# Will this change to a Trainium2 kernel pass its check?

The kernel runs 3 model parts in a row (cnx2, whispe, mpt1b) on the 8 cores of one Trainium2 chip. It is written with Tile and Bass and kept as a source tree under src/, which a build step joins into one file. The check builds it, runs it in the instruction-level simulator with the race detector on, and compares the outputs with a reference. The source before the change passes.

## The change

~~~diff
--- a/src/cnx2/conv.py
+++ b/src/cnx2/conv.py
@@ -8,32 +8,34 @@
         cols_ps = b[7][:].bitcast(BF)
         dve.wait(pe.mark(nc.tensor.transpose(cols_ps[:, :72], t["rows1"][:, :], ident[:72, :72])))
         m_cols = dve.mark(nc.vector.tensor_copy(t["cols1"][:, :], cols_ps[:, :72]))
-        m_move = dve.mark(nc.vector.tensor_copy(t["move"][:, :], t["move32"][:, :]))
-        pe.wait(m_move)
+        for lane in (act, pool, dve):
+            lane.wait(m_cols)
+        def diagonals(k):
+            marks = {}
+            for j in range(TAPS):
+                out, tap = t["diag"][:, k * TAPS + j, :], t["cols1"][:, COL_TAPS + j * 8 + k:COL_TAPS + j * 8 + k + 1]
+                if j < 4:
+                    marks[0] = dve.mark(nc.vector.tensor_scalar_mul(out, ident[:], tap))
+                elif j < 6:
+                    marks[1] = act.mark(nc.scalar.activation(out, ident[:], ACT.Copy, scale=tap))
+                else:
+                    marks[2] = pool.mark(nc.gpsimd.tensor_scalar_mul(out, ident[:], tap))
+            return marks.values()
+        m_diag = [diagonals(k) for k in range(2)]
+        pe.wait(dve.mark(nc.vector.tensor_copy(t["move"][:, :], t["move32"][:, :])))
         m_x = []
         for half, bank in ((0, b[0]), (1, b[6])):
-            ps = bank[:].bitcast(BF)
+            ps = bank[:]
             for k in range(4):
                 at = (4 * half + k) * 128
-                m = nc.tensor.transpose(ps[:, k * WINDOW:(k + 1) * WINDOW], t["xw"][:, at:at + 128], t["move"][:, :])
+                m = nc.tensor.matmul(ps[:, k * WINDOW:(k + 1) * WINDOW], t["xw"][:, at:at + 128], t["move"][:, :], start=True, stop=True)
             m = pe.mark(m)
             lane, copy = ((act, nc.scalar.copy), (dve, nc.vector.tensor_copy))[half]
             lane.wait(m)
             m_x.append(lane.mark(copy(xT[half][:].rearrange("p k c -> p (k c)"), ps[:, :4 * WINDOW])))
-        act.wait(m_cols)
-        pool.wait(m_cols)
-        dve.wait(m_cols)
+        m_diag += [diagonals(k) for k in range(2, 8)]
         for k in range(8):
-            marks = [m_x[k // 4]]
-            for j in range(TAPS):
-                out, tap = t["diag"][:, k * TAPS + j, :], t["cols1"][:, COL_TAPS + j * 8 + k:COL_TAPS + j * 8 + k + 1]
-                if j < 4:
-                    m_d = dve.mark(nc.vector.tensor_scalar_mul(out, ident[:], tap))
-                elif j < 6:
-                    m_a = act.mark(nc.scalar.activation(out, ident[:], ACT.Copy, scale=tap))
-                else:
-                    m_p = pool.mark(nc.gpsimd.tensor_scalar_mul(out, ident[:], tap))
-            pe.wait(*marks, m_d, m_a, m_p)
+            pe.wait(m_x[k // 4], *m_diag[k])
             o = b[1 + k // 4][:OWN, (k % 4) * 128:(k % 4 + 1) * 128]
             for j in range(TAPS):
                 m = nc.tensor.matmul(o, xT[k // 4][:, k % 4, j:j + OWN], t["diag"][:, k * TAPS + j, :], start=(j == 0), stop=(j == TAPS - 1))
--- /dev/null
+++ b/src/cnx2/fold.py
@@ -0,0 +1,8 @@
+def fold(g):
+    t, L, nc = g.t, g.lanes, g.nc
+    with L.section("cnx2.fold") as done:
+        for m in range(4):
+            k = L.dve.mark(nc.vector.tensor_mul(t["wdn1"][:, m, :], t["wdn1"][:, m, :], t["ls1"][:]))
+        done(k, t["wdn1"], t["ls1"])
+        done(L.pool.mark(nc.gpsimd.tensor_mul(t["brows"][0:1, :], t["brows"][0:1, :], t["ls1"][0:1, :])), t["brows"], t["ls1"])
+
--- a/src/cnx2/load.py
+++ b/src/cnx2/load.py
@@ -1,8 +1,7 @@
 from concourse import bass
 def window(g):
-    t, pid = g.t, g.pid
-    start = g.nc.s_assert_within(pid * 96 - (pid // 7) * 3 - ((pid + 7) // 8) * 3, 0, 666)
-    return [(t["xw"], [(t["xw"][:, :], g.ins["cnx2_x"][bass.ds(start, 102), :])]),
+    t, pid, x = g.t, g.pid, g.ins["cnx2_x"]
+    return [(t["xw"], [(t["xw"][0:112, :], x[bass.ds(pid * 92, 112), :]), (t["xw"][112:124, :], x[bass.ds(pid * 92 + 112, 12), :])]),
             (t["move32"], [(t["move32"][:, :], g.moves[bass.ds(pid, 1), :, :].rearrange("a i j -> (a i) j"))])]
 def vectors(g):
     t, ins = g.t, g.ins
@@ -11,20 +10,14 @@
         parts.append((t["rows1"][at:at + 8, :], ins[name][:].rearrange("(k c) -> k c", c=128)))
         at += 8
     return [(t["rows1"], parts)]
-def weights(g):
-    t, ins = g.t, g.ins
-    up = ins["cnx2_w_up0"][:, :].rearrange("(k p) n -> p k n", p=128)
-    down = ins["cnx2_w_down0"][:, :].rearrange("(k p) n -> p k n", p=128)
-    return [(t["wup1a"], [(t["wup1a"][:], up[:, 0:4, :])]), (t["wup1b"], [(t["wup1b"][:], up[:, 4:8, :])]), (t["wdn1"], [(t["wdn1"][:], down)])]
+def up_weights(g):
+    t, up = g.t, g.ins["cnx2_w_up0"][:, :].rearrange("(k p) n -> p k n", p=128)
+    return [(t[n], [(t[n][:, k:k + 2, :], up[:, at + k:at + k + 2, :]) for k in (0, 2)]) for n, at in (("wup1a", 0), ("wup1b", 4))]
+def down_weights(g):
+    t, down = g.t, g.ins["cnx2_w_down0"][:, :].rearrange("(k p) n -> p k n", p=128)
+    ls = g.ins["cnx2_ls0"][:].rearrange("(a c) -> a c", a=1).to_broadcast([128, 1024])
+    return [(t["wdn1"], [(t["wdn1"][:, k, :], down[:, k, :]) for k in range(4)]), (t["ls1"], [(t["ls1"][:], ls)])]
 def residual(g):
-    t, x = g.t, g.ins["cnx2_x"]
-    own = x[:, :].rearrange("(t r) c -> t r c", r=128)[:, bass.ds(g.pid * 16, 16), :]
-    ls = g.ins["cnx2_ls0"][:].rearrange("(h c) -> h c", h=2)
-    half = lambda n, h: slice(n * h, n * h + n)
-    col = lambda h: slice(512 * h, 512 * h + 512)
-    groups = []
-    for xr, lsr, rows, ts in (("xr1", "ls1", 64, range(4)), ("xr1B", "ls1B", 32, range(4, 6))):
-        groups.append((t[xr], [(t[xr][rows * h + 16 * (k - ts[0]):rows * h + 16 * (k - ts[0]) + 16, :], own[k, :, col(h)]) for h in range(2) for k in ts]))
-        groups.append((t[lsr], [(t[lsr][half(rows, h), :], ls[h:h + 1, :].to_broadcast([rows, 512])) for h in range(2)]))
-    return groups
+    t, own = g.t, g.ins["cnx2_x"][:, :].rearrange("(t r) c -> t r c", r=128)[:, bass.ds(g.pid * 16, 16), :]
+    return [(t["xr1"], [(t["xr1"][16 * k:16 * k + 16, :], own[k]) for k in range(6)])]
 
--- a/src/cnx2/merge.py
+++ b/src/cnx2/merge.py
@@ -1,19 +1,20 @@
-from src.common.consts import ALU
 def merge(g, rest):
     t, L, nc, b = g.t, g.lanes, g.nc, g.banks
     pe, act, dve, pool = L.all
-    rows, s = (32, "B") if rest else (64, "")
+    rows, at, s, bank = (32, 64, "B", b[7]) if rest else (64, 0, "", b[6])
     arrivals = [(t["yr1c"], k, 4 + k) for k in range(2)] if rest else [(t["yr1" + "ab"[k // 2]], k % 2, k) for k in range(4)]
-    tmp, y, ls, xr, bank = t["t1" + s], t["y0" + s], t["ls1" + s], t["xr1" + s], b[7 if rest else 6]
+    y = t["y0" + s]
     with L.section("cnx2.merge" + s) as done:
-        for h in range(2):
-            out, cols = bank[rows * h:rows * h + rows, :], slice(512 * h, 512 * h + 512)
-            nc.tensor.matmul(out, t["ones"][0:1, :rows], t["brows"][0:1, cols], start=True, stop=False)
-            for n, (yr, k, sel) in enumerate(arrivals):
+        half = [(bank[rows * h:rows * h + rows, :], slice(512 * h, 512 * h + 512)) for h in range(2)]
+        for out, cols in half:
+            nc.tensor.matmul(out, t["ident"][at:at + rows, at:at + rows], t["xr1"][at:at + rows, cols], start=True, stop=False)
+        for out, cols in half:
+            nc.tensor.matmul(out, t["ones"][0:1, :rows], t["brows"][0:1, cols], start=False, stop=False)
+        for n, (yr, k, sel) in enumerate(arrivals):
+            for out, cols in half:
                 mm = nc.tensor.matmul(out, t["sel"][:, sel, :rows], yr[:, k, cols], start=False, stop=(n == len(arrivals) - 1))
         m = pe.mark(mm)
-        done(m, bank, t["ones"], t["brows"], t["sel"], *{id(a): a for a, _, _ in arrivals}.values())
-        dve.wait(m)
-        dve.wait(dve.mark(nc.vector.tensor_tensor(tmp[:], bank[:2 * rows, :], ls[:], ALU.mult)))
-        done(dve.mark(nc.vector.tensor_tensor(y[:], tmp[:], xr[:], ALU.add)), bank, tmp, ls, xr, y)
+        done(m, bank, t["ident"], t["xr1"], t["ones"], t["brows"], t["sel"], *{id(a): a for a, _, _ in arrivals}.values())
+        act.wait(m)
+        done(act.mark(nc.scalar.copy(y[:], bank[:2 * rows, :])), bank, y)
 
--- a/src/cnx2/plan.py
+++ b/src/cnx2/plan.py
@@ -1,17 +1,16 @@
 from src.common.consts import BF, F32
 PLAN = {
     "wup1a": ("wa", 0, [128, 4, 512], BF), "wup1b": ("wa", 4096, [128, 4, 512], BF), "wdn1": ("wa", 8192, [128, 4, 1024], BF),
-    "xw": ("hd", 0, [102, 1024], BF), "hid1": ("hd", 2048, [128, 4, 768], BF),
+    "xw": ("hd", 0, [124, 1024], BF), "hid1": ("hd", 2048, [128, 4, 768], BF),
     "diag": ("d", 0, [128, 56, 128], BF),
     "yp1a": ("d", 0, [128, 2, 1024], BF), "yp1b": ("d", 4096, [128, 2, 1024], BF), "yp1c": ("d", 8192, [128, 2, 1024], BF),
     "h1a": ("h1", 0, [128, 8, 4, 96], BF), "h1b": ("h1", 6144, [128, 8, 4, 96], BF),
     "yr1a": ("yr", 0, [128, 2, 1024], BF), "yr1b": ("yr", 4096, [128, 2, 1024], BF), "yr1c": ("yr", 8192, [128, 2, 1024], BF),
     "xT0": ("s1", 0, [128, 4, 102], BF), "xT1": ("s1", 832, [128, 4, 102], BF), "z1": ("s1", 1664, [96, 1024], BF),
     "hs1a": ("s1", 3712, [128, 4, 96], BF), "hs1b": ("s1", 4480, [128, 4, 96], BF),
-    "t1": ("s1", 1664, [128, 512], F32), "t1B": ("s1", 1664, [64, 512], F32),
-    "xr1": ("s1", 5248, [128, 512], BF), "xr1B": ("s1", 6272, [64, 512], BF),
-    "ls1": ("s1", 7296, [128, 512], BF), "ls1B": ("s1", 8320, [64, 512], BF),
-    "rows1": ("s1", 9344, [72, 128], BF), "move": ("s1", 9600, [102, 102], BF), "move32": ("s1", 11040, [102, 102], F32), "junk1": ("s1", 9856, [128, 384], BF),
+    "xr1": ("s1", 5248, [96, 1024], BF), "ls1": ("s1", 7296, [128, 1024], BF),
+    "rows1": ("s1", 9344, [72, 128], BF), "move": ("s1", 9600, [124, 102], BF), "move32": ("s1", 11040, [124, 102], F32),
+    "junk1": ("s1", 9856, [128, 384], BF),
     "st1": ("s1", 10624, [96, 2, 6], F32), "mv1": ("s1", 10688, [96, 2], F32), "rs1": ("s1", 10720, [96, 1], F32),
     "nm1": ("s1", 10752, [96, 1], F32), "sq1": ("s1", 10784, [128, 8], F32), "size1": ("s1", 10816, [128, 4], F32),
     "part1": ("s1", 10848, [128, 1], F32), "allp1": ("s1", 10880, [128, 8], F32), "tot1": ("s1", 10912, [128, 4], F32),
--- a/src/common/consts.py
+++ b/src/common/consts.py
@@ -10,42 +10,42 @@
     "ident": ("const", 0, [128, 128], BF), "ident32": ("const", 256, [128, 128], F32), "ones": ("const", 768, [128, 128], BF),
     "mean4096": ("const", 1024, [128, 128], F32), "pairs": ("const", 1536, [128, 2, 128], F32),
     "sel": ("const", 2560, [128, 6, 64], BF), "eps": ("const", 3328, [128, 2], F32),     "selrow": ("const", 3392, [128, 2, 128], BF), "ones32": ("const", 3904, [128, 1], F32), "row32": ("const", 6656, [1, 130], F32),
-    "halves": ("const", 7200, [128, 2, 16], BF),
+    "halves": ("const", 7200, [128, 2, 16], BF), "sign": ("const", 7264, [128, 1], F32), "mod16": ("const", 7296, [128, 16], F32),
     "cols1": ("const", 3936, [128, 72], F32), "cols2": ("const", 4224, [128, 48], F32), "cols3": ("const", 4416, [128, 16], F32),
     "bias3": ("const", 4480, [128, 2], F32), "dist3": ("const", 4512, [128, 1], F32), "slope3": ("const", 4544, [128, 2], BF),
     "brows": ("const", 4576, [97, 1024], BF), "power": ("const", 6624, [128, 2], F32),
 }
 def window_table():
-    r, i, j = np.arange(8)[:, None, None], np.arange(102)[None, :, None], np.arange(102)[None, None, :]
-    start = np.where(r == 0, 0, np.where(r == 7, 666, 96 * r - 3))
-    return (start + i == 96 * r - 3 + j).astype(np.float32)
-def pair_table():
-    p = np.arange(128)
-    same = (p[:, None] % 64 == p[None, :] % 64).astype(np.float32)
-    sign = np.where(p[:, None] < 64, 1.0, -1.0).astype(np.float32)
-    return np.stack([0.5 * same, 0.5 * same * sign], 1)
-def sel_table():
-    p, q = np.arange(128)[:, None, None], np.arange(64)[None, None, :]
-    t = np.arange(6)[None, :, None]
-    return ((p % 16 == q % 16) & (q // 16 == np.where(t < 4, t, t - 4))).astype(np.float32)
-def selrow_table():
-    p, q = np.arange(128)[:, None, None], np.arange(128)[None, None, :]
-    h = np.arange(2)[None, :, None]
-    return ((p % 64 == q % 64) & (p // 64 == h)).astype(np.float32)
-def build(nc, t):
+    r, i, j = np.arange(8)[:, None, None], np.arange(124)[None, :, None], np.arange(102)[None, None, :]
+    return (92 * r + i == 96 * r - 3 + j).astype(np.float32)
+def identities(nc, t):
     make_identity(nc, t["ident"][:])
     nc.vector.memset(t["ones"][:], 1.0)
     nc.vector.memset(t["power"][:, 0:1], -0.5)
     nc.vector.memset(t["power"][:, 1:2], 0.5)
-    nc.vector.memset(t["mean4096"][:], 1.0 / 4096)
-    nc.vector.memset(t["ones32"][:], 1.0)
-    nc.vector.memset(t["halves"][:], 0.0)
+def selections(nc, t):
+    v, ident, pairs, sel, selrow = nc.vector, t["ident"], t["pairs"], t["sel"], t["selrow"]
+    v.memset(t["mean4096"][:], 1.0 / 4096)
+    v.memset(t["ones32"][:], 1.0)
+    v.memset(t["halves"][:], 0.0)
     for h in range(2):
-        nc.vector.memset(t["halves"][:, h, 8 * h:8 * h + 8], 1.0)
-    nc.vector.memset(t["row32"][:, 0:128], 1.0)
-    nc.vector.memset(t["row32"][:, 128:129], 0.0)
-    nc.vector.memset(t["row32"][:, 129:130], 1e-5)
-    nc.vector.tensor_copy(t["ident32"][:], t["ident"][:])
-    for name, table in (("pairs", pair_table()), ("sel", sel_table()), ("selrow", selrow_table())):
-        nc.gpsimd.dma_start(out=t[name][:], in_=nc.inline_tensor(table, name=f"{name}_table")[:])
+        v.memset(t["halves"][:, h, 8 * h:8 * h + 8], 1.0)
+    v.memset(t["row32"][:, 0:128], 1.0)
+    v.memset(t["row32"][:, 128:129], 0.0)
+    v.memset(t["row32"][:, 129:130], 1e-5)
+    v.tensor_copy(t["ident32"][:], ident[:])
+    v.memset(t["sign"][0:64, :], 1.0)
+    v.memset(t["sign"][64:128, :], -1.0)
+    for h in range(2):
+        v.scalar_tensor_tensor(pairs[:, 0, 64 * h:64 * h + 64], ident[:, 0:64], 0.5, ident[:, 64:128], ALU.mult, ALU.add)
+    for h in range(2):
+        v.scalar_tensor_tensor(pairs[:, 0, 64 * h:64 * h + 64], ident[:, 64:128], -0.5, pairs[:, 0, 64 * h:64 * h + 64], ALU.mult, ALU.add)
+    v.tensor_scalar_mul(pairs[:, 1, :], pairs[:, 0, :], t["sign"][:, 0:1])
+    v.memset(selrow[:], 0.0)
+    for h in range(2):
+        v.tensor_scalar(selrow[64 * h:64 * h + 64, h, :], pairs[64 * h:64 * h + 64, 0, :], 2.0, None, ALU.mult)
+    v.memset(sel[:], 0.0)
+    v.reduce_sum(t["mod16"][:], ident[:].rearrange("p (g i) -> p i g", i=16), axis=AX.X)
+    for g in range(6):
+        v.tensor_copy(sel[:, g, 16 * (g % 4):16 * (g % 4) + 16], t["mod16"][:])
 
--- a/src/mpt1b/load.py
+++ b/src/mpt1b/load.py
@@ -2,13 +2,14 @@
 from src.mpt1b.config import CHUNKS, OUT_COLS, PER
 def cache(g, kind):
     src = g.ins[f"mpt1b_{kind.lower()}_past"][:, :, :, :].rearrange("b h s e -> s b h e")
-    return [(g.t[f"{kind}{c}"], [(g.t[f"{kind}{c}"][:], src[:, c * PER:(c + 1) * PER, :, :])]) for c in range(CHUNKS)]
+    half = PER // 2
+    return [(g.t[f"{kind}{c}"], [(g.t[f"{kind}{c}"][:, i:i + half, :, :], src[:, c * PER + i:c * PER + i + half, :, :]) for i in (0, half)]) for c in range(CHUNKS)]
 def weights(g):
     t, ins = g.t, g.ins
-    return [(t[f"w{n}3"], [(t[f"w{n}3"][:], ins[f"mpt1b_w_{n}"][:, :].rearrange("(k p) n -> p k n", p=128))]) for n in "qkv"]
+    return [(t[f"w{n}3"], [(t[f"w{n}3"][:, k:k + 4, :], ins[f"mpt1b_w_{n}"][:, :].rearrange("(k p) n -> p k n", p=128)[:, k:k + 4, :]) for k in range(0, 16, 4)]) for n in "qkv"]
 def out_weights(g):
     src = g.ins["mpt1b_w_o"][:, :].rearrange("(k p) (q c) -> q p k c", p=128, q=2)[:, :, :, bass.ds(g.pid * OUT_COLS, OUT_COLS)]
-    return [(g.t["wo3"], [(g.t["wo3"][:, :, q, :], src[q]) for q in range(2)])]
+    return [(g.t["wo3"], [(g.t["wo3"][:, k:k + 8, q, :], src[q][:, k:k + 8, :]) for k in (0, 8) for q in range(2)])]
 def vectors(g):
     t, ins = g.t, g.ins
     return [(t["rows3"], [(t["rows3"][:], ins["mpt1b_g_a"][:].rearrange("(k c) -> k c", c=128))]),
--- a/src/schedule.py
+++ b/src/schedule.py
@@ -1,6 +1,7 @@
 from src.cnx2 import load as load1
 from src.cnx2.conv import conv
 from src.cnx2.down import down
+from src.cnx2.fold import fold
 from src.cnx2.grn import scale, sizes
 from src.cnx2.merge import merge
 from src.cnx2.norm import norm
@@ -26,26 +27,30 @@
     nc, t, st = g.nc, g.t, g.stream
     st.issue("load.window", load1.window(g))
     st.issue("load.vectors1", load1.vectors(g), queue=nc.scalar)
-    consts.build(nc, t)
-    st.issue("load.weights1", load1.weights(g))
-    st.issue("load.vectors2", load2.vectors(g) + load2.bias_rows(g) + load1.residual(g))
-    st.issue("load.qkv2", load2.attention(g)[:1])
+    consts.identities(nc, t)
+    st.issue("load.up1", load1.up_weights(g))
+    g.K = load3.cache(g, "K")
+    st.issue("load.K", g.K[:4])
 def layer_1(g):
     t, b, st = g.t, g.banks, g.stream
     conv(g)
     norm(g)
+    st.issue("load.small", load2.vectors(g) + load2.bias_rows(g), queue=g.nc.scalar)
+    st.issue("load.down1", load1.down_weights(g))
+    consts.selections(g.nc, t)
+    for c in range(4):
+        flip(g, c, (b[3 + c % 2 * 2], b[4 + c % 2 * 2]))
     columns(g, "2", t["rows2"], config2.N_COLS, b[7], t["cols2"])
-    K = load3.cache(g, "K")
-    st.issue("load.K", K[:6], after=[t["h1b"]])
+    fold(g)
+    st.issue("load.K2", g.K[4:] + load2.qkv_weights(g) + load1.residual(g), after=[t["h1b"]])
     up(g)
     sizes(g)
-    for c in range(2):
-        flip(g, c, (b[4], b[5]))
-    st.issue("load.K2", K[6:] + load2.attention(g)[1:], after=[t["allp1"]])
+    flip(g, 4, (b[3], b[4]))
+    st.issue("load.o2", load2.out_weights(g), after=[t["allp1"]])
     scale(g)
     for c in range(3):
         down(g, c)
-    flip(g, 2, (b[4], b[5]))
+    flip(g, 5, (b[4], b[5]))
     merge(g, False)
 def enter_whispe(g):
     t, b, st = g.t, g.banks, g.stream
@@ -56,7 +61,7 @@
     for c in "ab":
         g.ex.gather(t["h2" + c][:], t["hs2" + c][:], "R p k c -> S p k R c")
     merge(g, True)
-    for c in range(3, 8):
+    for c in range(6, 8):
         flip(g, c, (b[3 + c % 2 * 2], b[4 + c % 2 * 2]))
     st.issue("load.mlp2", load2.mlp(g), after=[t["h2b"]])
     st.issue("load.weights3", load3.vectors(g) + load3.weights(g))
--- a/src/whispe/load.py
+++ b/src/whispe/load.py
@@ -9,12 +9,15 @@
     b, row = g.t["brows"], lambda n: g.ins[n][:].rearrange("(a c) -> a c", a=1)
     return [(b, [(b[0:1, :], row("cnx2_b_down0")), (b[ROW_O:ROW_O + 1, :], row("whispe_b_o")),
                  (b[ROW_DOWN:ROW_DOWN + 1, :], row("whispe_b_down")), (b[ROW_UP:ROW_UP + 1, :512], row("whispe_b_up"))])]
-def attention(g):
+def qkv_weights(g):
     t, ins = g.t, g.ins
-    by_tile = lambda n: ins[n][:, :].rearrange("(k p) n -> p k n", p=128)
-    return [(t["wqkv2"], [(t["wqkv2"][:, i, :, :], by_tile(f"whispe_w_{n}")) for i, n in enumerate("qkv")]), (t["wo2"], [(t["wo2"][:], by_tile("whispe_w_o"))])]
+    return [(t["wqkv2"], [(t["wqkv2"][:, i, :, :], by_tile(ins[f"whispe_w_{n}"])) for i, n in enumerate("qkv")])]
+def out_weights(g):
+    t, src = g.t, by_tile(g.ins["whispe_w_o"])
+    return [(t["wo2"], [(t["wo2"][:, k, :], src[:, k, :]) for k in range(8)])]
 def mlp(g):
-    t, ins = g.t, g.ins
-    by_tile = lambda n: ins[n][:, :].rearrange("(k p) n -> p k n", p=128)
-    return [(t["wup2"], [(t["wup2"][:], by_tile("whispe_w_up"))]), (t["wdn2"], [(t["wdn2"][:], by_tile("whispe_w_down"))])]
+    t, up, down = g.t, by_tile(g.ins["whispe_w_up"]), by_tile(g.ins["whispe_w_down"])
+    return [(t["wup2"], [(t["wup2"][:, k:k + 2, :], up[:, k:k + 2, :]) for k in range(0, 8, 2)]), (t["wdn2"], [(t["wdn2"][:, k, :], down[:, k, :]) for k in range(4)])]
+def by_tile(w):
+    return w[:, :].rearrange("(k p) n -> p k n", p=128)
 
~~~

## Review

Hazards: s1 bytes of move32 and ls1, the late constants, banks of flips 0 to 4. Which plan entries of src/ lie in which region and at which offset, so that the bytes of move32, ls1, xr1, wdn1, hid1, diag and the K tiles can be compared with their neighbours?

~~~text
$ grep -rnE '\("(const|wa|wb|ks|kt|d|h1|hd|yr|s1|s2)",' src
src/mpt1b/plan.py:4:    **{f"K{c}": ("ks", 4096 * c, [128, PER, 2, 128], BF) for c in range(CHUNKS)},
src/mpt1b/plan.py:5:    **{f"V{c}": ("ks", 4096 * c, [128, PER, 2, 128], BF) for c in range(CHUNKS)},
src/mpt1b/plan.py:6:    **{f"KT{c}": ("kt", 4096 * c, [128, PER, 2, 128], BF) for c in range(CHUNKS)},
src/mpt1b/plan.py:7:    "wq3": ("wa", 0, [128, 16, 256], BF), "wk3": ("wa", 8192, [128, 16, 256], BF), "wv3": ("d", 0, [128, 16, 256], BF),
src/mpt1b/plan.py:8:    "wo3": ("yr", 0, [128, 16, 2, 128], BF),
src/mpt1b/plan.py:9:    "rmix3": ("h1", 8192, [128, 8, 128], BF), "ry2": ("hd", 0, [128, 8, 128], F32),
src/mpt1b/plan.py:10:    "z3": ("s1", 0, [128, 512], BF),
src/mpt1b/plan.py:11:    "h3la": ("s1", 1024, [128, 4, 64], BF), "h3lb": ("s1", 1536, [128, 4, 64], BF), "h3ha": ("s1", 2048, [128, 4, 64], BF), "h3hb": ("s1", 2560, [128, 4, 64], BF),
src/mpt1b/plan.py:12:    "qT3": ("s1", 3072, [128, 128], BF), "prod3": ("s1", 3328, [128, 128], F32), "vT3": ("s1", 3840, [128, 128], F32),
src/mpt1b/plan.py:13:    "S3": ("s1", 4352, [128, 128], F32), "T3": ("s1", 4864, [128, 129], F32), "P3": ("s1", 5408, [128, 128], BF),
src/mpt1b/plan.py:14:    "pT3": ("s1", 5664, [128, 128], BF), "D3": ("s1", 5920, [128, 128], BF), "mix3": ("s1", 6176, [128, 128], BF),
src/mpt1b/plan.py:15:    "o3": ("s1", 6432, [128, 128], F32), "y1r": ("s1", 6944, [128, 1024], BF), "y2": ("s1", 8992, [128, 1024], BF),
src/mpt1b/plan.py:16:    "rows3": ("s1", 11264, [16, 128], BF), "mx3": ("s1", 11520, [128, 1], F32), "sm3": ("s1", 11552, [128, 1], F32),
src/cnx2/plan.py:3:    "wup1a": ("wa", 0, [128, 4, 512], BF), "wup1b": ("wa", 4096, [128, 4, 512], BF), "wdn1": ("wa", 8192, [128, 4, 1024], BF),
src/cnx2/plan.py:4:    "xw": ("hd", 0, [102, 1024], BF), "hid1": ("hd", 2048, [128, 4, 768], BF),
src/cnx2/plan.py:5:    "diag": ("d", 0, [128, 56, 128], BF),
src/cnx2/plan.py:6:    "yp1a": ("d", 0, [128, 2, 1024], BF), "yp1b": ("d", 4096, [128, 2, 1024], BF), "yp1c": ("d", 8192, [128, 2, 1024], BF),
src/cnx2/plan.py:7:    "h1a": ("h1", 0, [128, 8, 4, 96], BF), "h1b": ("h1", 6144, [128, 8, 4, 96], BF),
src/cnx2/plan.py:8:    "yr1a": ("yr", 0, [128, 2, 1024], BF), "yr1b": ("yr", 4096, [128, 2, 1024], BF), "yr1c": ("yr", 8192, [128, 2, 1024], BF),
src/cnx2/plan.py:9:    "xT0": ("s1", 0, [128, 4, 102], BF), "xT1": ("s1", 832, [128, 4, 102], BF), "z1": ("s1", 1664, [96, 1024], BF),
src/cnx2/plan.py:10:    "hs1a": ("s1", 3712, [128, 4, 96], BF), "hs1b": ("s1", 4480, [128, 4, 96], BF),
src/cnx2/plan.py:11:    "t1": ("s1", 1664, [128, 512], F32), "t1B": ("s1", 1664, [64, 512], F32),
src/cnx2/plan.py:12:    "xr1": ("s1", 5248, [128, 512], BF), "xr1B": ("s1", 6272, [64, 512], BF),
src/cnx2/plan.py:13:    "ls1": ("s1", 7296, [128, 512], BF), "ls1B": ("s1", 8320, [64, 512], BF),
src/cnx2/plan.py:14:    "rows1": ("s1", 9344, [72, 128], BF), "move": ("s1", 9600, [102, 102], BF), "move32": ("s1", 11040, [102, 102], F32), "junk1": ("s1", 9856, [128, 384], BF),
src/cnx2/plan.py:15:    "st1": ("s1", 10624, [96, 2, 6], F32), "mv1": ("s1", 10688, [96, 2], F32), "rs1": ("s1", 10720, [96, 1], F32),
src/cnx2/plan.py:16:    "nm1": ("s1", 10752, [96, 1], F32), "sq1": ("s1", 10784, [128, 8], F32), "size1": ("s1", 10816, [128, 4], F32),
src/cnx2/plan.py:17:    "part1": ("s1", 10848, [128, 1], F32), "allp1": ("s1", 10880, [128, 8], F32), "tot1": ("s1", 10912, [128, 4], F32),
src/cnx2/plan.py:18:    "inv1": ("s1", 10944, [128, 1], F32), "sc1": ("s1", 10976, [128, 4], F32),
src/cnx2/plan.py:19:    "y0": ("s2", 0, [128, 512], BF), "y0B": ("s2", 1024, [64, 512], BF),
src/common/arena.py:5:    ("const", 8192),
src/common/arena.py:6:    ("wa", 16384),
src/common/arena.py:7:    ("wb", 38912),
src/common/arena.py:8:    ("ks", 32768),
src/common/arena.py:9:    ("kt", 32768),
src/common/arena.py:10:    ("d", 14336),
src/common/arena.py:11:    ("h1", 12288),
src/common/arena.py:12:    ("hd", 8192),
src/common/arena.py:13:    ("yr", 12288),
src/common/arena.py:14:    ("s1", 12544),
(69 lines in all)
~~~

The K tiles have eight separate 4096-byte places, and xr1 (5248 to 7296) ends where ls1 begins; ls1 ends at rows1 (9344). The change moves most constants after conv and norm. Which lines of src/ read pairs, sel, selrow, mean4096, ones32, halves, row32, ident32, eps or power, and does one of them run before consts.selections?

~~~text
$ grep -rnE '"(pairs|sel|selrow|mean4096|ones32|halves|row32|ident32|eps|power|ones)"\]' src
src/mpt1b/mix.py:14:        dve.wait(pe.mark(nc.tensor.matmul(b_d[:, :128], t["ones"][:], t["D3"][:], start=True, stop=True)))
src/mpt1b/mix.py:22:        done(m, *caches, t["pT3"], t["ones"], t["D3"], t["ident"], b_p, b_d, b_m)
src/mpt1b/scores.py:17:        nc.tensor.matmul(b_t[:, PAST:PAST + 1], t["prod3"][:], t["ones32"][:, 0:1], start=True, stop=True)
src/mpt1b/scores.py:19:        m = pe.mark(nc.tensor.transpose(b_t[:, :PAST], S[:], t["ident32"][:]))
src/mpt1b/scores.py:20:        done(m, *caches, t["qT3"], t["prod3"], t["ones32"], t["ident32"], S, b_s, b_t)
src/mpt1b/out.py:7:            m = pe.mark(nc.tensor.matmul(banks[h][:], t["selrow"][:, h, :], t["y1A"][:], start=True, stop=True))
src/mpt1b/out.py:10:        done(m, t["selrow"], t["y1A"], *banks)
src/cnx2/norm.py:13:        m = pool.mark(nc.gpsimd.tensor_tensor(rs[:, :], rs[:, :], t["power"][:OWN, 0:1], ALU.pow))
src/cnx2/norm.py:36:        done((pool, pool.n), rs, t["power"])
src/cnx2/grn.py:10:        dve.wait(pool.mark(nc.gpsimd.tensor_tensor(size[:], tot[:], t["power"][:, 1:2].to_broadcast([128, 4]), ALU.pow)))
src/cnx2/grn.py:12:        done((pool, pool.n), tot, size, t["power"])
src/cnx2/grn.py:19:        m = pe.mark(nc.tensor.matmul(bank[:, 0:8], t["mean4096"][:, :], t["allp1"][:, :], start=True, stop=True))
src/cnx2/grn.py:20:        done(m, t["mean4096"], t["allp1"], bank)
src/cnx2/merge.py:11:            nc.tensor.matmul(out, t["ones"][0:1, :rows], t["brows"][0:1, cols], start=True, stop=False)
src/cnx2/merge.py:13:                mm = nc.tensor.matmul(out, t["sel"][:, sel, :rows], yr[:, k, cols], start=False, stop=(n == len(arrivals) - 1))
src/cnx2/merge.py:15:        done(m, bank, t["ones"], t["brows"], t["sel"], *{id(a): a for a, _, _ in arrivals}.values())
src/common/norm.py:16:        nc.tensor.matmul(bank[:, 0:2], t["pairs"][:, 0, :], mv[:, 0:2], start=True, stop=False)
src/common/norm.py:17:        nc.tensor.matmul(bank[:, 0:2], t["row32"][:, 0:128], t["row32"][:, 128:130], start=False, stop=True)
src/common/norm.py:18:        dve.wait(pe.mark(nc.tensor.matmul(bank[:, 2:3], t["pairs"][:, 1, :], mv[:, 0:1], start=True, stop=True)))
src/common/norm.py:21:        dve.wait(pool.mark(nc.gpsimd.tensor_tensor(rs[:], rs[:], t["power"][:, 0:1], ALU.pow)))
src/common/norm.py:23:        done((pe, pe.n), mv, t["pairs"], t["row32"], bank)
src/common/norm.py:24:        done((pool, pool.n), rs, t["power"])
src/common/consts.py:37:    nc.vector.memset(t["ones"][:], 1.0)
src/common/consts.py:38:    nc.vector.memset(t["power"][:, 0:1], -0.5)
src/common/consts.py:39:    nc.vector.memset(t["power"][:, 1:2], 0.5)
src/common/consts.py:40:    nc.vector.memset(t["mean4096"][:], 1.0 / 4096)
src/common/consts.py:41:    nc.vector.memset(t["ones32"][:], 1.0)
src/common/consts.py:42:    nc.vector.memset(t["halves"][:], 0.0)
src/common/consts.py:44:        nc.vector.memset(t["halves"][:, h, 8 * h:8 * h + 8], 1.0)
src/common/consts.py:45:    nc.vector.memset(t["row32"][:, 0:128], 1.0)
src/common/consts.py:46:    nc.vector.memset(t["row32"][:, 128:129], 0.0)
src/common/consts.py:47:    nc.vector.memset(t["row32"][:, 129:130], 1e-5)
src/common/consts.py:48:    nc.vector.tensor_copy(t["ident32"][:], t["ident"][:])
src/whispe/mlp.py:34:            nc.tensor.matmul(out, t["ones"][ROW_DOWN:ROW_DOWN + 1, :64], t["brows"][ROW_DOWN:ROW_DOWN + 1, cols], start=True, stop=False)
src/whispe/mlp.py:36:                m = nc.tensor.matmul(out, t["sel"][:, k, :], t["yr2" + "ab"[k // 2]][:, k % 2, cols], start=False, stop=(k == 3))
src/whispe/mlp.py:38:        done(m, t["ones"], t["brows"], t["sel"], t["yr2a"], t["yr2b"], bank)
src/whispe/mlp_first.py:9:            nc.tensor.matmul(out, t["brows"][ROW_UP:ROW_UP + 1, cols], t["ones"][ROW_UP:ROW_UP + 1, :64], start=True, stop=False)
src/whispe/mlp_first.py:22:        done((pe, pe.n), t["brows"], t["ones"], t["wup2"], t["hAa"], t["hAb"], t["hidA"], t["wdn2"], b_up, *downs)
src/whispe/mlp_first.py:30:            nc.tensor.matmul(bank[:16, :], t["halves"][ROW_DOWN:ROW_DOWN + 1, h, :], t["brows"][ROW_DOWN:ROW_DOWN + 1, 512 * h:512 * h + 512], start=(h == 0), stop=False)
src/whispe/mlp_first.py:32:            m = nc.tensor.matmul(bank[:16, 256 * c:256 * c + 256], t["sel"][:, 0, :16], t["rypA" + "ab"[c]][:], start=False, stop=(c == 1))
(43 lines in all)
~~~

The printed lines read pairs, sel, selrow, mean4096, ones32, row32, halves and ident32 after selections, while norm.py:13 reads power, which identities still sets. Bytes sign 7264 and mod16 7296 to 7360 stay free. Which pages of docs explain done= and the values a semaphore of a section takes in later sections?

~~~text
$ grep -rnE 'done=|`done`|done table' docs
(library or docs, not printed)
~~~

The search pointed to docs/trainium-docs/programming-models/02-tile.md lines 118 to 160 and says values count from a section's entry. What exactly must done list, and how do sections share a semaphore?

~~~text
$ cat -n docs/trainium-docs/programming-models/02-tile.md | sed -n '114,172p'
(library or docs, not printed)
~~~

02-tile.md line 147 says that the values in done= count from the section's entry, and item 4 at line 171 leaves it to the kernel to order, by a wait or drain inside the body, matmuls that write one PSUM bank from two PE row tiles. The new merge B reads ident and xr1 at rows 64 to 95, then ones at row 0. Where do docs define row tiles?

~~~text
$ grep -rnE '[Rr]ow[ -]?(tile|group)s?|tile_position|row_grp' docs
(library or docs, not printed)
~~~

01-tensor-engine.md lines 431 and 433 derive the tile from the operands' start partitions and say two unordered row tiles in one bank and quadrant collide; 02-psum.md lines 187 and 189 describe collisions. What do the lines of 02-psum.md around 189 say of two matmuls of different row tiles?

~~~text
$ cat -n docs/trainium-docs/memories/02-psum.md | sed -n '180,206p'
(library or docs, not printed)
~~~

02-psum.md line 187 rules out two TensorE writes from different row tiles to one bank at once: the docs name the row tile hazard. Where does lib/concourse check or model it, that is, does a race detector or simulator stub speak of row tiles, strips or matmuls in one bank?

~~~text
$ grep -rnE '[Rr]ow[ _-](tile|group|strip)s?|row_grp|same[ _]bank|psum_collision|PSUM_COLLISION' lib/concourse
(library or docs, not printed)
~~~

The search pointed to lib/concourse/race_detector.pyi lines 47 and 48, which name such matmuls. What does race_detector.pyi say of two row tiles?

~~~text
$ cat -n lib/concourse/race_detector.pyi | sed -n '1,80p'
(library or docs, not printed)
~~~

race_detector.pyi lines 44 to 49 describe PsumBankConflict and count among its cases matmuls of different row tiles that write the same quadrant of a bank. Which matmuls of src/ use partial rows, and does the passing kernel pair disjoint row tiles in one bank?

~~~text
$ grep -rnE 'tensor\.(matmul|transpose)\(|^ROW_|tile_position|\.drain\(' src
src/mpt1b/mix.py:9:        m = pe.mark(nc.tensor.transpose(ps[:, :128], t["P3"][:], t["ident"][:]))
src/mpt1b/mix.py:14:        dve.wait(pe.mark(nc.tensor.matmul(b_d[:, :128], t["ones"][:], t["D3"][:], start=True, stop=True)))
src/mpt1b/mix.py:20:                m = nc.tensor.matmul(b_m[:, c:c + 1], caches[s // PER][:, s % PER, h, :], t["pT3"][:, c:c + 1], start=True, stop=True)
src/mpt1b/cache.py:11:                m = nc.tensor.transpose(ps[:, i * 128:(i + 1) * 128], K[:, b0 + i // 2, i % 2, :], t["ident"][:])
src/mpt1b/scores.py:12:                m = nc.tensor.matmul(b_s[:, c:c + 1], caches[s // PER][:, s % PER, h, :], t["qT3"][:, c:c + 1], start=True, stop=True)
src/mpt1b/scores.py:17:        nc.tensor.matmul(b_t[:, PAST:PAST + 1], t["prod3"][:], t["ones32"][:, 0:1], start=True, stop=True)
src/mpt1b/scores.py:19:        m = pe.mark(nc.tensor.transpose(b_t[:, :PAST], S[:], t["ident32"][:]))
src/mpt1b/qkv.py:17:                m = nc.tensor.transpose(ps[:, j * 128:(j + 1) * 128], t["z3"][:, at:at + 128], t["ident"][:])
src/mpt1b/qkv.py:38:                    m = nc.tensor.matmul(out, w[:, 8 * (x // 8) + tile_of(kk), 128 * h:128 * h + 128], src, start=(x == 0), stop=(x == 15))
src/mpt1b/out.py:7:            m = pe.mark(nc.tensor.matmul(banks[h][:], t["selrow"][:, h, :], t["y1A"][:], start=True, stop=True))
src/mpt1b/out.py:17:                m = nc.tensor.matmul(bank[64 * q:64 * q + 64, :128], t["rmix3"][:, k // 2, (k % 2) * 64:(k % 2) * 64 + 64], t["wo3"][:, k, q, :], start=(k == 0), stop=(k == 15))
src/cnx2/down.py:10:                mm = nc.tensor.matmul(bank[:], hid[:, m, tile * 128:(tile + 1) * 128], w[:, m, h * 512:(h + 1) * 512], start=(m == 0), stop=(m == 3))
src/cnx2/norm.py:23:                m = nc.tensor.transpose(ps[:, k * OWN:(k + 1) * OWN], z[:, (4 * c + k) * 128:(4 * c + k + 1) * 128], t["ident"][:OWN, :OWN])
src/cnx2/grn.py:19:        m = pe.mark(nc.tensor.matmul(bank[:, 0:8], t["mean4096"][:, :], t["allp1"][:, :], start=True, stop=True))
src/cnx2/merge.py:11:            nc.tensor.matmul(out, t["ones"][0:1, :rows], t["brows"][0:1, cols], start=True, stop=False)
src/cnx2/merge.py:13:                mm = nc.tensor.matmul(out, t["sel"][:, sel, :rows], yr[:, k, cols], start=False, stop=(n == len(arrivals) - 1))
src/cnx2/conv.py:9:        dve.wait(pe.mark(nc.tensor.transpose(cols_ps[:, :72], t["rows1"][:, :], ident[:72, :72])))
src/cnx2/conv.py:18:                m = nc.tensor.transpose(ps[:, k * WINDOW:(k + 1) * WINDOW], t["xw"][:, at:at + 128], t["move"][:, :])
src/cnx2/conv.py:39:                m = nc.tensor.matmul(o, xT[k // 4][:, k % 4, j:j + OWN], t["diag"][:, k * TAPS + j, :], start=(j == 0), stop=(j == TAPS - 1))
src/cnx2/up.py:12:                    mm = nc.tensor.matmul(b[i][:, :384], w[:, k, m * 128:(m + 1) * 128], h1[:, 4 * h:4 * h + 4, k, :], start=(part == 0 and k == 0), stop=(part == 1 and k == 3))
src/common/transpose.py:11:                m = nc.tensor.transpose(ps[:, j * 128:(j + 1) * 128], z[:, at:at + 128], t["ident"][:])
src/common/transpose.py:28:        m = pe.mark(nc.tensor.transpose(ps[:, :n], rows[:n, :], t["ident"][:n, :n]))
src/common/norm.py:16:        nc.tensor.matmul(bank[:, 0:2], t["pairs"][:, 0, :], mv[:, 0:2], start=True, stop=False)
src/common/norm.py:17:        nc.tensor.matmul(bank[:, 0:2], t["row32"][:, 0:128], t["row32"][:, 128:130], start=False, stop=True)
src/common/norm.py:18:        dve.wait(pe.mark(nc.tensor.matmul(bank[:, 2:3], t["pairs"][:, 1, :], mv[:, 0:1], start=True, stop=True)))
src/whispe/config.py:8:ROW_O, ROW_DOWN, ROW_UP = 32, 64, 96
src/whispe/mlp.py:8:            mm = nc.tensor.matmul(bank[:], t["wup2"][:, tile_of(kk), 128 * m:128 * m + 128], t["hm" + "ab"[kk // 4]][:, :, kk % 4, :], start=(kk == 0), stop=(kk == 7))
src/whispe/mlp.py:22:                mm = nc.tensor.matmul(bank[:], t["hid2"][:, m, tile * 128:(tile + 1) * 128], t["wdn2"][:, m, h * 512:(h + 1) * 512], start=(m == 0), stop=(m == 3))
src/whispe/mlp.py:34:            nc.tensor.matmul(out, t["ones"][ROW_DOWN:ROW_DOWN + 1, :64], t["brows"][ROW_DOWN:ROW_DOWN + 1, cols], start=True, stop=False)
src/whispe/mlp.py:36:                m = nc.tensor.matmul(out, t["sel"][:, k, :], t["yr2" + "ab"[k // 2]][:, k % 2, cols], start=False, stop=(k == 3))
src/whispe/mlp_first.py:9:            nc.tensor.matmul(out, t["brows"][ROW_UP:ROW_UP + 1, cols], t["ones"][ROW_UP:ROW_UP + 1, :64], start=True, stop=False)
src/whispe/mlp_first.py:11:                mm = nc.tensor.matmul(out, t["wup2"][:, tile_of(kk), cols], t["hA" + "ab"[kk // 4]][:, kk % 4, :], start=False, stop=(kk == 7))
src/whispe/mlp_first.py:18:                    mm = nc.tensor.matmul(downs[c][64 * h:64 * h + 64, :256], t["hidA"][:, m, :], t["wdn2"][:, m, at:at + 256], start=(m == 0), stop=(m == 3))
src/whispe/mlp_first.py:30:            nc.tensor.matmul(bank[:16, :], t["halves"][ROW_DOWN:ROW_DOWN + 1, h, :], t["brows"][ROW_DOWN:ROW_DOWN + 1, 512 * h:512 * h + 512], start=(h == 0), stop=False)
src/whispe/mlp_first.py:32:            m = nc.tensor.matmul(bank[:16, 256 * c:256 * c + 256], t["sel"][:, 0, :16], t["rypA" + "ab"[c]][:], start=False, stop=(c == 1))
src/whispe/attend.py:11:            m = nc.tensor.matmul(bank[hp, :], t["qT"][hp, 64 * q:64 * q + 64], t["kT"][hp, :], start=True, stop=True)
src/whispe/attend.py:28:            m = nc.tensor.transpose(ps[:, k * 128:(k + 1) * 128], P[:, k * 128:(k + 1) * 128], t["ident"][:])
src/whispe/attend.py:36:                m = nc.tensor.matmul(out[hp, :64], t["v2"][:, k, hp], PT[:, k, hp], start=(k == 0), stop=(k == 3))
src/whispe/qkv.py:11:                    m = nc.tensor.matmul(b[i][:], w[:, i, tile_of(4 * c + kk), :], h[:, kk, :, :], start=(c == 0 and kk == 0), stop=(c == 1 and kk == 3))
src/whispe/qkv.py:16:                    m = nc.tensor.matmul(b[2][:, k * 128:(k + 1) * 128], h[:, kk, 2 * k:2 * k + 2, :], w[:, 2, tile_of(4 * c + kk), :], start=(c + k + kk == 0), stop=(c == 1 and k == 3 and kk == 3))
(44 lines in all)
~~~

No printed match shows a drain; mlp.py:34 to 36 put K=128 operands after one row, attend.py:11 uses row halves with outputs at hp. Does src/cnx2/merge.py lines 1 to 18 hold a wait or drain on PE between its matmuls, and which engine reads the bank?

~~~text
$ cat -n src/cnx2/merge.py | sed -n '1,18p'
1	from src.common.consts import ALU
2	def merge(g, rest):
3	    t, L, nc, b = g.t, g.lanes, g.nc, g.banks
4	    pe, act, dve, pool = L.all
5	    rows, s = (32, "B") if rest else (64, "")
6	    arrivals = [(t["yr1c"], k, 4 + k) for k in range(2)] if rest else [(t["yr1" + "ab"[k // 2]], k % 2, k) for k in range(4)]
7	    tmp, y, ls, xr, bank = t["t1" + s], t["y0" + s], t["ls1" + s], t["xr1" + s], b[7 if rest else 6]
8	    with L.section("cnx2.merge" + s) as done:
9	        for h in range(2):
10	            out, cols = bank[rows * h:rows * h + rows, :], slice(512 * h, 512 * h + 512)
11	            nc.tensor.matmul(out, t["ones"][0:1, :rows], t["brows"][0:1, cols], start=True, stop=False)
12	            for n, (yr, k, sel) in enumerate(arrivals):
13	                mm = nc.tensor.matmul(out, t["sel"][:, sel, :rows], yr[:, k, cols], start=False, stop=(n == len(arrivals) - 1))
14	        m = pe.mark(mm)
15	        done(m, bank, t["ones"], t["brows"], t["sel"], *{id(a): a for a, _, _ in arrivals}.values())
16	        dve.wait(m)
17	        dve.wait(dve.mark(nc.vector.tensor_tensor(tmp[:], bank[:2 * rows, :], ls[:], ALU.mult)))
18	        done(dve.mark(nc.vector.tensor_tensor(y[:], tmp[:], xr[:], ALU.add)), bank, tmp, ls, xr, y)
~~~

merge.py lines 9 to 14 hold no PE wait or drain. Does src/whispe/attend.py separate its row halves by a wait, or by different quadrants of the bank?

~~~text
$ cat -n src/whispe/attend.py | sed -n '1,50p'
1	from src.common.consts import ACT, ALU, AX, BF
2	from src.whispe.config import COL_V
3	def scores(g, q):
4	    t, L, nc, b = g.t, g.lanes, g.nc, g.banks
5	    pe, act, dve, pool = L.all
6	    s = str(q % 2)
7	    P, mx, sm, bank = t["P" + s], t["mx" + s], t["sm" + s], b[3 + q % 2]
8	    with L.section(f"whispe.scores{q}") as done:
9	        for h in range(2):
10	            hp = slice(64 * h, 64 * h + 64)
11	            m = nc.tensor.matmul(bank[hp, :], t["qT"][hp, 64 * q:64 * q + 64], t["kT"][hp, :], start=True, stop=True)
12	        dve.wait(pe.mark(m))
13	        act.wait(dve.mark(nc.vector.reduce_max(mx[:], bank[:], axis=AX.X, negate=True)))
14	        dve.wait(act.mark(nc.scalar.activation(P[:], bank[:], ACT.Exp, bias=mx[:, 0:1], accum_out=sm[:])))
15	        dve.wait(dve.mark(nc.vector.reciprocal(sm[:], sm[:])))
16	        dve.mark(nc.vector.tensor_scalar_mul(P[:], P[:], sm[:, 0:1]))
17	        done((pe, pe.n), t["qT"], t["kT"], bank)
18	        done((act, act.n), P, mx, sm, bank)
19	        done((dve, dve.n), P, mx, sm, bank)
20	def mix(g, q):
21	    t, L, nc, b = g.t, g.lanes, g.nc, g.banks
22	    pe, act, dve, pool = L.all
23	    s = str(q % 2)
24	    P, PT, bank, out = t["P" + s], t["PT" + s], b[5 + q % 2], b[7]
25	    with L.section(f"whispe.mix{q}") as done:
26	        ps = bank[:].bitcast(BF)
27	        for k in range(4):
28	            m = nc.tensor.transpose(ps[:, k * 128:(k + 1) * 128], P[:, k * 128:(k + 1) * 128], t["ident"][:])
29	        m = pe.mark(m)
30	        done(m, P, t["ident"])
31	        act.wait(m)
32	        pe.wait(act.mark(nc.scalar.copy(PT[:].rearrange("p k q -> p (k q)"), ps[:, :512])))
33	        for h in range(2):
34	            hp = slice(64 * h, 64 * h + 64)
35	            for k in range(4):
36	                m = nc.tensor.matmul(out[hp, :64], t["v2"][:, k, hp], PT[:, k, hp], start=(k == 0), stop=(k == 3))
37	        m = pe.mark(m)
38	        dve.wait(m)
39	        bias = t["cols2"][:, COL_V:COL_V + 1]
40	        if q == 0:
41	            done(dve.mark(nc.vector.tensor_scalar(t["mixA"][:], out[:, :64], bias, None, ALU.add)), t["mixA"])
42	        dst = t["mixT"][:, 4 * (q % 2):4 * (q % 2) + 4, q // 2, :]
43	        dve.mark(nc.vector.tensor_scalar(dst, out[:, :64].rearrange("p (r i) -> p r i", i=16), bias, None, ALU.add))
44	        done((pe, pe.n), PT, t["v2"], bank, out)
45	        done((act, act.n), PT, bank)
46	        done((dve, dve.n), t["mixT"], out, t["cols2"])
47	    if q == 0:
48	        g.ex.gather(t["rmixA"][:], t["mixA"][:], "R p q -> S p R q")
49	    if q == 7:
50	        g.ex.scatter(t["rmix"][:], t["mixT"][:].rearrange("p s t i -> p (s t i)"), "R p (S c) -> S p R c")
~~~

attend.py:9 to 11 puts row halves in one bank without a wait, but into different quadrants. Flips 0 to 3 move ahead of up and onto banks 3 to 6. Does src/mpt1b/cache.py name its banks, K tile and KT tile in done, so that Tile orders flips 0 to 5 with conv, norm and up?

~~~text
$ cat -n src/mpt1b/cache.py | sed -n '1,15p'
1	from src.common.consts import BF
2	from src.mpt1b.config import PER
3	def flip(g, c, banks):
4	    t, L, nc = g.t, g.lanes, g.nc
5	    pe, act, dve, pool = L.all
6	    K, KT = t[f"K{c}"], t[f"KT{c}"]
7	    with L.section(f"mpt1b.flip{c}") as done:
8	        for half, (lane, copy) in enumerate(((dve, nc.vector.tensor_copy), (act, nc.scalar.copy))):
9	            ps, b0 = banks[half][:].bitcast(BF), half * PER // 2
10	            for i in range(8):
11	                m = nc.tensor.transpose(ps[:, i * 128:(i + 1) * 128], K[:, b0 + i // 2, i % 2, :], t["ident"][:])
12	            lane.wait(pe.mark(m))
13	            out = KT[:, b0:b0 + PER // 2, :, :].rearrange("p b h s -> p (b h s)")
14	            done(lane.mark(copy(out, ps[:, :])), KT, banks[half])
15	        done((pe, pe.n), K, t["ident"], *banks)
~~~

cache.py named its tiles. attend.py uses different quadrants for its row halves; in the new merge B both row tiles write the same quadrants. Does the check report that collision?

## Verdict

1. Old merge.py:11-13 opened each half with the one-row ones matmul (row 0), then sel with K=128. No two disjoint row tiles met in bank 7.
2. The change opens merge B with ident[64:96] x xr1[64:96]: row tile 64, output partitions 0-31 and 32-63. Then ones[0:1] x brows[0:1], row tile 0, adds to the same partitions of bank 7. Between the two on each half stands just one matmul of the other half.
3. PE has no wait or drain there. 02-tile.md item 4 leaves this order to the kernel; 02-psum.md:187 rules the pair out and race_detector.pyi:44-49 names it PsumBankConflict. attend.py:9-11 also mixes row halves in one bank, but in different quadrants; merge B shares the quadrant. Merge A takes rows 0-63, which contain row 0. This hazard weighs most and should fire.
4. Bytes: xr1 ends at 7296, ls1 at 9344, where rows1 starts; sign (7264) and mod16 (7296-7360) are free; the K tiles have eight separate 4096-byte places. Closed.
5. Window: 7*92+124=768; power stays early; the printed readers of the other constants come after selections. Closed.
6. Flip names K, KT, ident and banks in done. Closed.

Forecast: data race.

## The check

~~~text
tile_stack_cnx2_whispe_mpt1b.py: 36 modules, 1076 lines
E   concourse.bass_interp.WorkerRaceCondition: Worker process crashed during simulation: 1 (exit code 1), 2 (exit code 1), 4 (exit code 1), 5 (exit code 1), 7 (exit code 1), 8 (exit code 1)
E   Worker 1 raised bass_rust.PsumBankConflict: PSUM bank conflict (core 0): PE WRITE(bank7) and the earlier PE WRITE(bank7) both use PSUM bank 7, partitions 0-31, and nothing orders them: the earlier instruction is PE instruction #303 and engine PE is only synchronized with PE instructions through #298. PSUM collision: two Tensor Engine matmuls from different row tiles (stationary operands at SBUF partitions 64 and 0, tiling mode 32x32) write the same PSUM bank quadrant (partitions 0-31 and 0-31) without ordering. The PE array runs different row tiles of one tiling mode concurrently; on trn2 this is NRT error 1004 (PSUM_COLLISION) at 4 or more fp32 columns per matmul and silently wrong sums at 1-2 columns. Order the two with a semaphore wait, or put them on different banks. (neuron-cc's scheduler fences such pairs, in a pass concourse does not run; Tile serializes the accesses to each PSUM bank.)
E   Prior Instruction I-1102 :  PE Matmult out=[dt.float32@bank7_set:[[512, 32], [1, 512]]] in=[dt.bfloat16@timed_kernel/xr1_134_set+65536:[[1024, 32], [1, 512]], dt.bfloat16@timed_kernel/ident_94_set+8256:[[128, 32], [1, 32]]] start_tensor_calc=True stop_tensor_calc=False tile_size=(32, 32) tile_position=(64, 0)  layer=timed_kernel
E   Current Instruction I-1104 :  PE Matmult out=[dt.float32@bank7_set:[[512, 32], [1, 512]]] in=[dt.bfloat16@timed_kernel/brows_113_set:[[1024, 1], [1, 512]], dt.bfloat16@timed_kernel/ones_96_set:[[128, 1], [1, 32]]] start_tensor_calc=False stop_tensor_calc=False tile_size=(32, 32) tile_position=(0, 0)  layer=timed_kernel
E   Prior WRITE AP: PhysicalAccessPattern(ap=[[512, 32], [1, 512]], offset=0, dtype=dt.float32, dynamic_ap_info=None, memref='bank7', memsetref='bank7_set', shape_register=None, bass_ap=None)
E   Current WRITE AP: PhysicalAccessPattern(ap=[[512, 32], [1, 512]], offset=0, dtype=dt.float32, dynamic_ap_info=None, memref='bank7', memsetref='bank7_set', shape_register=None, bass_ap=None)
E   Prior Instruction Traceback:
E     File "test_sim_stack_cnx2_whispe_mpt1b.py", line 1161, in test_tile_stack_cnx2_whispe_mpt1b
E       _rtest()
E     File "test_sim_stack_cnx2_whispe_mpt1b.py", line 867, in test_tile_stack_cnx2_whispe_mpt1b
E       _ret = tile_stack_cnx2_whispe_mpt1b_kernel(tc, ins, outs)
E     File "src/main.py:38, in tile_stack_cnx2_whispe_mpt1b_kernel
E       schedule__run(g)
E     File "src/schedule.py:22, in schedule__run
E       schedule__enter_whispe(g)
E     File "src/schedule.py:63, in schedule__enter_whispe
E       cnx2_merge__merge(g, True)
E     File "src/cnx2/merge.py:10, in cnx2_merge__merge
E       nc.tensor.matmul(out, t["ident"][at:at + rows, at:at + rows], t["xr1"][at:at + rows, cols], start=True, stop=False)
E   Current Instruction Traceback:
E     File "test_sim_stack_cnx2_whispe_mpt1b.py", line 1161, in test_tile_stack_cnx2_whispe_mpt1b
E       _rtest()
E     File "test_sim_stack_cnx2_whispe_mpt1b.py", line 867, in test_tile_stack_cnx2_whispe_mpt1b
E       _ret = tile_stack_cnx2_whispe_mpt1b_kernel(tc, ins, outs)
E     File "src/main.py:38, in tile_stack_cnx2_whispe_mpt1b_kernel
E       schedule__run(g)
E     File "src/schedule.py:22, in schedule__run
E       schedule__enter_whispe(g)
E     File "src/schedule.py:63, in schedule__enter_whispe
E       cnx2_merge__merge(g, True)
E     File "src/cnx2/merge.py:12, in cnx2_merge__merge
E       nc.tensor.matmul(out, t["ones"][0:1, :rows], t["brows"][0:1, cols], start=False, stop=False)
E   (The other workers' errors are in this exception's `raised`, and on stderr.)
1 failed
~~~

## Finding the cause

The check answered yes: worker 1 reports PsumBankConflict on bank 7, partitions 0-31, between the ident and ones matmuls of merge B, at merge.py lines 10 and 12. This patch starts the identity matmul at row 0 and contracts over 96 rows. Does the changed kernel then run without the conflict and match the reference?

The message names two PE writes to bank 7, partitions 0-31: the ident matmul at merge.py:10 with tile_size (32, 32) at tile_position (64, 0), and the ones matmul at merge.py:12 with tile_size (32, 32) at (0, 0). The call is merge(g, True) at schedule.py:63, where at is 64 and rows is 32. Slicing both operands from row 64 puts the residual on another row tile than the bias row, in one tiling mode, and no PE wait stands between them. The change set this off by adding the residual on PE with xr1[at:at + rows]. Taking rows 0 to 95 with ident columns 64 to 95 selects the same residual rows from a tile that starts at row 0 and covers row 0.

~~~diff
--- a/src/cnx2/merge.py
+++ b/src/cnx2/merge.py
@@ -7,7 +7,7 @@
     with L.section("cnx2.merge" + s) as done:
         half = [(bank[rows * h:rows * h + rows, :], slice(512 * h, 512 * h + 512)) for h in range(2)]
         for out, cols in half:
-            nc.tensor.matmul(out, t["ident"][at:at + rows, at:at + rows], t["xr1"][at:at + rows, cols], start=True, stop=False)
+            nc.tensor.matmul(out, t["ident"][:at + rows, at:at + rows], t["xr1"][:at + rows, cols], start=True, stop=False)
         for out, cols in half:
             nc.tensor.matmul(out, t["ones"][0:1, :rows], t["brows"][0:1, cols], start=False, stop=False)
         for n, (yr, k, sel) in enumerate(arrivals):
~~~

The conflict on bank 7 should be gone, because the residual matmul of merge B then starts at row 0 like the ones matmul. Merge A keeps its operands. The extra rows meet zeros of ident, so the values should stay the same and the check likely passes.

~~~text
tile_stack_cnx2_whispe_mpt1b.py: 36 modules, 1076 lines
Relative error of output 0 in the simulator: 2.859e-03
Relative error of output 1 in the simulator: 4.528e-03
Relative error of output 2 in the simulator: 5.828e-03
1 passed
~~~

## Why

In src/cnx2/merge.py the change adds the residual on PE. For merge(g, True), ident and xr1 were sliced from row 64, while the ones and brows matmul starts at row 0. The first run raised PsumBankConflict on this pair: 32x32 tiles at (64, 0) and (0, 0), both writing bank 7, partitions 0-31, unordered; merge.py places no PE wait between them. With both slices widened to rows 0 to 95, the run passed. That patch moved the starting row and raised the row count from 32 to 96 together, so the runs do not separate the two.

What failed in this merge was two 32x32 matmuls from rows 64 and 0 writing one bank quadrant unordered; what held was the residual taken over rows 0 to 95, and the old merge, which had no such pair.

Read before the verdict: docs/trainium-docs/programming-models/02-tile.md:114-172, docs/trainium-docs/memories/02-psum.md:180-206, lib/concourse/race_detector.pyi:1-80, src/cnx2/merge.py:1-18, src/whispe/attend.py:1-50, src/mpt1b/cache.py:1-15.
